# Will this change to a Trainium2 kernel pass its check?

The kernel runs 3 model parts in a row (starcoder3, gmlpb, pe) on the 8 cores of one Trainium2 chip. It is written with Tile and Bass and kept as a source tree under src/, which a build step joins into one file. The check builds it, runs it in the instruction-level simulator with the race detector on, and compares the outputs with a reference. The source before the change passes.

## The change

~~~diff
--- a/src/common/fold.py
+++ b/src/common/fold.py
@@ -1,23 +1,36 @@
-def fold(s, got, p, arrived, ring, extra=()):
-    pe, n, ident = s.pe, got.shape[2], s.c["ident"]
+from src.common.kit import ALU
+MIDDLE = 64
+def build(s):
+    pool, comb = s.pool, s.comb
+    mark = pool.mark(pool.e.memset(comb, 0.0))
+    t = comb[:, MIDDLE : MIDDLE + 16]
+    for r in range(8):
+        pool.wait(mark)
+        mark = pool.mark(pool.e.affine_select(out=t, in_=t, compare_op=ALU.not_equal, fill=1.0, base=-16 * r, pattern=[[-1, 16]], channel_multiplier=1))
+    s.m["comb"] = mark
+def window(s, i, rows):
+    return s.comb[:, MIDDLE - 16 * i : MIDDLE - 16 * i + rows]
+def fold(s, got, tiles, rows, arrived, ring, residual, ready):
+    pe, n = s.pe, got.shape[2]
     b, ps = ring.take(pe)
-    for lhsT, rhs, ready in extra:
-        pe.wait(ready)
-        pe.e.matmul(ps[:p, :n], lhsT=lhsT, rhs=rhs, start=lhsT is extra[0][0], stop=False)
+    o = ps[:rows, :n]
+    pe.wait(ready, s.m["comb"])
+    pe.e.matmul(o, lhsT=s.c["ident"][:rows, :rows], rhs=residual, start=True, stop=False)
     pe.wait(arrived)
-    for r in range(8):
-        last = pe.e.matmul(ps[:p, :n], lhsT=ident[:p, :p], rhs=got[:p, r], start=not extra and r == 0, stop=r == 7)
-    return b, ps[:p, :n], pe.mark(last)
-def fold_halves(s, got, p, n, arrived, ring, bias):
-    pe, ident = s.pe, s.c["ident"]
+    for i in tiles:
+        last = pe.e.matmul(o, lhsT=window(s, i, rows), rhs=got[:, i], start=False, stop=i == tiles[-1])
+    return b, o, pe.mark(last)
+def fold_halves(s, got, tiles, n, arrived, ring, bias):
+    pe, rows = s.pe, 16 * len(tiles)
     ones, row, ready = bias
     b, ps = ring.take(pe)
     pe.wait(ready)
     for h in range(2):
-        pe.e.matmul(ps[64 * h : 64 * h + p, :n], lhsT=ones, rhs=row[:, h * n : (h + 1) * n], start=True, stop=False)
+        pe.e.matmul(ps[64 * h : 64 * h + rows, :n], lhsT=ones[:, :rows], rhs=row[:, h * n : (h + 1) * n], start=True, stop=False)
     pe.wait(*arrived)
-    for r in range(8):
+    for i in tiles:
         for h in range(2):
-            last = pe.e.matmul(ps[64 * h : 64 * h + p, :n], lhsT=ident[:p, :p], rhs=got[:p, r, h * n : (h + 1) * n], start=False, stop=r == 7)
+            o = ps[64 * h : 64 * h + rows, :n]
+            last = pe.e.matmul(o, lhsT=window(s, i, rows), rhs=got[:, i, h * n : (h + 1) * n], start=False, stop=i == tiles[-1])
     return b, ps, pe.mark(last)
 
--- a/src/gmlp/order.py
+++ b/src/gmlp/order.py
@@ -9,7 +9,7 @@
         enter.norm_in(s, b, x, ready)
         fill(s, 2)
         if b == 0:
-            down.own(s, 0, 64, 80, s.down_ring, s.act)
+            down.own(s, 0, range(4, 5), s.down_ring, s.act)
         enter.turn(s, b, ring)
         enter.project(s, b, big)
         if b == 0:
--- a/src/pe/mlp.py
+++ b/src/pe/mlp.py
@@ -1,7 +1,7 @@
 from src.common.fold import fold_halves
 from src.common.kit import ALU, ACT
 from src.pe.config import N, T, D, TILES
-def up(s, ring, between):
+def up(s, ring):
     pe, act, dve, blocks = s.pe, s.act, s.dve, []
     for m in range(4):
         b, ps = ring.take(pe)
@@ -9,8 +9,6 @@
         for k in range(8):
             last = pe.e.matmul(ps[:, :T], lhsT=s.ew["w_up"][:, k, m * 128 : (m + 1) * 128], rhs=s.eh2[:, k], start=k == 0, stop=k == 7)
         blocks.append((b, ps[:, :T], pe.mark(last)))
-        if m == 1:
-            between()
     rstd, shift = s.espread[:, 0], s.espread[:, 1]
     dve.wait(*s.m["spread"], s.m["egw"])
     for m, (b, ps, done) in enumerate(blocks):
@@ -39,11 +37,11 @@
             mark = clock.mark(clock.e.copy(out, ps) if clock is s.act else clock.e.tensor_copy(out, ps))
             ring.give(b, mark)
             marks.append(mark)
-        s.m["egot", j] = s.exchange.scatter(f"edn{j}", s.egot[:48, :, j * 512 : (j + 1) * 512], s.epart[:, :, j * 512 : (j + 1) * 512], "R (S p) i f -> S (i p) R f", marks)
+        s.m["egot", j] = s.exchange.scatter(f"edn{j}", s.egot[:, :, j * 512 : (j + 1) * 512], s.epart[:, :, j * 512 : (j + 1) * 512], "R (S p) i f -> S (R p) i f", marks)
 def own(s, ring):
     dve, marks = s.dve, []
     bias = (s.c["ones"][96:97, :48], s.rows_c[96:97, :], s.m["ebd"])
-    b, ps, mark = fold_halves(s, s.egot[:48], 48, 512, [s.m["egot", 0], s.m["egot", 1]], ring, bias)
+    b, ps, mark = fold_halves(s, s.egot, range(TILES), 512, [s.m["egot", 0], s.m["egot", 1]], ring, bias)
     dve.wait(mark, s.m["els_m"], s.m["ex2s"], *s.m["down_over"])
     out = s.all2[:, :].rearrange("(i s p) f -> s i p f", s=8, p=16)
     for j in range(2):
--- a/src/pe/order.py
+++ b/src/pe/order.py
@@ -10,7 +10,7 @@
     enter.own_columns(s, s.pid["pool"])
     plan.store_y1(s)
     enter.normalise(s, [B(i) for i in (1, 2, 3, 4)])
-    for j in (1, 2, 3):
+    for j in (1, 2, 3, 4):
         down.send(s, j, after=s.m["all1", 0])
     big, small = B(1, 2), B(3, 4)
     sr, tr, mr = B(6, 7), B(3, 4), B(5)
@@ -19,7 +19,6 @@
     v = qkv.block(s, "w_v", big)
     qkv.evacuate(s, "w_q", q, big, small)
     qkv.evacuate(s, "w_v", v, big, small)
-    down.send(s, 4)
     for u in range(9):
         if u < 6:
             attend.scores(s, u, sr)
@@ -34,22 +33,24 @@
     attend.send(s)
     fill(s, 99)
     s.m["down_over"] = [(s.pe, s.pe.n)]
-    for j in (1, 2):
-        down.own(s, j, 0, 80, B(0, 5), s.act)
-    down.send_rows(s, 1)
+    own = lambda j: down.own(s, j, range(5), B(0), s.act)
+    own(1)
+    out.weight_sums(s, B(4))
     for t in range(3):
         out.tile(s, t, B(1, 2))
     out.send_stats(s)
     out.send_x2(s, B(3))
-    for j in (3, 4):
-        down.own(s, j, 0, 80, B(0, 5), s.act)
+    down.send(s, 5)
+    own(2)
+    down.send_rows(s, 1)
+    own(3)
+    out.statistics(s, [B(6), B(7)])
+    mlp.up(s, B(1, 2, 3, 4))
+    out.send_residual(s)
+    own(4)
     down.send_rows(s, 2)
-    down.send(s, 5, after=s.m["eh2"])
-    out.weight_sums(s, B(4))
-    mlp.up(s, B(1, 2, 3, 4), lambda: out.statistics(s, [B(6), B(7)]))
-    out.send_residual(s)
     mlp.down(s, B(4, 5, 6, 7))
-    down.own(s, 5, 0, 80, B(0), s.act)
+    own(5)
     down.send_rows(s, 3)
     mlp.own(s, B(1, 2))
 
--- a/src/pe/plan.py
+++ b/src/pe/plan.py
@@ -20,7 +20,7 @@
     s.ehid = a.take("ehid", [128, 4, T])
     s.ehn = Ring([a.take(f"ehn{i}", [128, 128]) for i in range(2)])
     s.ejunk = region(s, "F", 24 * 1024 + 1792).take("ejunk", [128, 128])
-    s.epart, s.egot, s.y2 = b.take("epart", [128, TILES, D]), b.take("egot", [128, 8, D]), b.take("y2", [48, D])
+    s.epart, s.egot, s.y2 = b.take("epart", [128, TILES, D]), b.take("egot", [128, TILES, D]), b.take("y2", [48, D])
     s.elm = region(s, "E", 28672).take("elm", [48, D])
     s.ebo = region(s, "F", 24 * 1024 + 1536).take("ebo", [1, 128])
     s.all2 = s.nc.dram_tensor("all2", [T, D], s.y2.dtype)
--- a/src/schedule.py
+++ b/src/schedule.py
@@ -31,9 +31,10 @@
     consts.place(s, g)
     vectors.place(s, g)
     s.cos, s.sin = g.take("cos", [128, 640]), g.take("sin", [128, 640])
+    s.comb = g.take("comb", [128, 144])
     s.eps, s.bq_scaled = g.take("eps", [128, 1], F32), g.take("bq_scaled", [128, 3], F32)
     s.ga, s.ba = g.take("ga", [128, 24]), g.take("ba", [128, 24])
-    early = s.early = region(s, "A")
+    early = s.early = region(s, "E")
     s.wide = [early.take(f"wide{i}", [128, 5, 128]) for i in range(2)]
     s.raw_tables = [early.take(n + "_raw", [128, 5, 64]) for n in ("cos", "sin")]
     first.place(s)
--- a/src/star/down.py
+++ b/src/star/down.py
@@ -10,10 +10,9 @@
     one = e.take("part1", [128, TILES, 1024])
     s.bd80 = region(s, "E").take("bd80", [80, D])
     s.part = [region(s, "E", 10240).take("part0", [128, TILES, 512]), one, e.take("part2", [128, TILES, 1536])]
-    s.got = [region(s, "G", s.xown_byte).take("got0", [80, 8, 512])]
-    s.got += [region(s, "D", 8192 * j).take(f"got{j + 1}", [80, 8, 512]) for j in range(3)]
-    s.got += [region(s, "E").take("got4", [80, 8, 512])]
-    s.got += [region(s, "B", 24576).take("got5", [80, 8, 512])]
+    s.got = [region(s, "G", s.xown_byte).take("got0", [128, TILES, 512])]
+    d = region(s, "D")
+    s.got += [d.take(f"got{j}", [128, TILES, 512]) for j in range(1, 6)]
     s.y0 = region(s, "C").take("y0", [80, D])
     s.all0 = [s.nc.dram_tensor(f"all0_{r}", [640, 512 * n], s.y0.dtype) for r, (_, n) in enumerate(ROWS)]
 def load(s, after):
@@ -48,19 +47,17 @@
     at = slice(512 * (j - first), 512 * (j - first) + 512)
     marks = [m for (jj, t), m in s.m["partial", g].items() if jj == j and t0 <= t < t0 + n]
     if (j, t0) == (0, 0):
-        marks.append(s.exchange.signal("free0", [s.m["residual_sent"], *s.m["h_read"]]))
-    if j == 4:
-        marks.append(s.exchange.signal("free4", s.m["part_sent", 1]))
-    out = s.got[j][16 * t0 : 16 * (t0 + n)]
-    mark = s.exchange.scatter(f"dn{j}_{t0}", out, s.part[g][:, t0 : t0 + n, at], "R (S p) i f -> S (i p) R f", [*marks, after])
+        marks.append(s.exchange.signal("free", [s.m["residual_sent"], *s.m["h_read"]]))
+    tiles = slice(t0, t0 + n)
+    mark = s.exchange.scatter(f"dn{j}_{t0}", s.got[j][:, tiles], s.part[g][:, tiles, at], "R (S p) i f -> S (R p) i f", [*marks, after])
     s.m.setdefault(("got", j), []).append(mark)
     s.m.setdefault(("part_sent", g), []).append(s.exchange.read)
-def own(s, j, first, last, ring, clock):
-    js = slice(j * 512, (j + 1) * 512)
-    res = (s.c["ident"][:last, :last], s.x2s.rearrange("p R f -> p (R f)")[:last, js], s.m["x2b"])
-    b, ps, mark = fold(s, s.got[j], last, s.m["got", j], ring, [res])
+def own(s, j, tiles, ring, clock):
+    js, first, rows = slice(j * 512, (j + 1) * 512), 16 * tiles[0], 16 * (tiles[-1] + 1)
+    res = s.x2s.rearrange("p R f -> p (R f)")[:rows, js]
+    b, ps, mark = fold(s, s.got[j], tiles, rows, s.m["got", j], ring, res, s.m["x2b"])
     clock.wait(mark)
-    out, src = s.y0[first:last, js], ps[first:last]
+    out, src = s.y0[first:rows, js], ps[first:]
     done = clock.mark(clock.e.copy(out, src) if clock is s.act else clock.e.tensor_copy(out, src))
     ring.give(b, done)
     s.m["folded", j] = mark
--- a/src/star/order.py
+++ b/src/star/order.py
@@ -1,4 +1,4 @@
-from src.common import consts, rope, vectors
+from src.common import consts, fold, rope, vectors
 from src.common.clock import Count
 from src.common.kit import ACT
 from src.gmlp import plan as gplan
@@ -14,6 +14,7 @@
     s.act.e.activation(s.ln_small[:, 0, 43:44], s.eps, ACT.Sqrt)
     vectors.load(s)
     consts.build(s)
+    fold.build(s)
     s.turn_ring = B(5, 6, 7)
     first.stats(s, 0)
     first.sums_on_act(s, 2)
@@ -136,7 +137,7 @@
     fill(s, 1)
     down.send(s, 0, 4, 1)
     fill(s, 2)
-    down.own(s, 0, 0, 64, s.down_ring, s.act)
+    down.own(s, 0, range(4), s.down_ring, s.act)
 def fill(s, n):
     for _ in range(n):
         j, t = next(s.bulk, (None, None))
~~~

## Review

The change replaces an identity fold by a comb window, moves s.early to region E, packs got1 to got5 in region D and reorders src/pe/order.py. Which files does src/ hold, so that each side of these changes can be located?

~~~text
$ wc -l src/*
    1 src/NAME
  206 src/build.py
   33 src/common/arena.py
   21 src/common/banks.py
   41 src/common/clock.py
   26 src/common/consts.py
   63 src/common/exchange.py
   22 src/common/fold.py
    7 src/common/kit.py
   62 src/common/norm.py
   14 src/common/plan.py
   41 src/common/rope.py
   40 src/common/softmax.py
   19 src/common/state.py
   20 src/common/stream.py
   34 src/common/vectors.py
    2 src/gmlp/config.py
   59 src/gmlp/enter.py
   64 src/gmlp/gate.py
   41 src/gmlp/order.py
   48 src/gmlp/plan.py
   17 src/gmlp/pos.py
   17 src/main.py
   34 src/pe/attend.py
    5 src/pe/config.py
   37 src/pe/enter.py
   55 src/pe/mlp.py
   54 src/pe/order.py
   61 src/pe/out.py
   53 src/pe/plan.py
   40 src/pe/qkv.py
   65 src/schedule.py
   60 src/star/attend.py
    7 src/star/config.py
   72 src/star/down.py
   89 src/star/first.py
   38 src/star/norm2.py
  145 src/star/order.py
   37 src/star/out.py
  101 src/star/qkv.py
   23 src/star/up.py
 1874 total
~~~

The listing gave 41 files, among them src/schedule.py with 65 lines. Where does src/schedule.py place region G, the early tiles and the other shared regions, and in which order does it run the phases?

~~~text
$ cat -n src/schedule.py | sed -n '1,65p'
1	from contextlib import ExitStack
2	from src.common import consts, vectors
3	from src.common.banks import Banks
4	from src.common.kit import F32
5	from src.common.plan import region
6	from src.common.state import State
7	from src.gmlp import order as gmlp
8	from src.gmlp import plan as gplan
9	from src.pe import order as pe
10	from src.pe import plan as eplan
11	from src.star import attend, down, first, norm2, out, qkv, up
12	from src.star import order as star
13	def run(tc, ins, outs):
14	    with ExitStack() as stack:
15	        s = State(tc, ins, stack)
16	        s.banks = Banks(s.arena)
17	        nc = tc.nc
18	        s.pid = {n: e.partition_id() for n, e in (("sp", nc.sync), ("pool", nc.gpsimd), ("dve", nc.vector), ("act", nc.scalar))}
19	        place(s)
20	        done = {}
21	        with tc.tile_critical(name="all", done=done):
22	            star.front(s)
23	            star.back(s)
24	            gmlp.run(s)
25	            pe.run(s)
26	            finish(s, done)
27	        with tc.If(s.pid["sp"] == 0):
28	            store(tc.nc, s, outs)
29	def place(s):
30	    g = s.g = region(s, "G")
31	    consts.place(s, g)
32	    vectors.place(s, g)
33	    s.cos, s.sin = g.take("cos", [128, 640]), g.take("sin", [128, 640])
34	    s.eps, s.bq_scaled = g.take("eps", [128, 1], F32), g.take("bq_scaled", [128, 3], F32)
35	    s.ga, s.ba = g.take("ga", [128, 24]), g.take("ba", [128, 24])
36	    early = s.early = region(s, "A")
37	    s.wide = [early.take(f"wide{i}", [128, 5, 128]) for i in range(2)]
38	    s.raw_tables = [early.take(n + "_raw", [128, 5, 64]) for n in ("cos", "sin")]
39	    first.place(s)
40	    out.place(s)
41	    norm2.place(s)
42	    s.q_byte = g.at_ - g.first
43	    qkv.place(s)
44	    up.place(s)
45	    attend.place(s)
46	    down.place(s)
47	    gplan.place(s)
48	    eplan.place(s)
49	def finish(s, done):
50	    s.pool.wait(*s.exchange.last)
51	    s.pool.mark(s.pool.e.nop())
52	    shown = {"all2": s.all2, "out1": s.out1, **{("all0", r): t for r, t in enumerate(s.all0)}}
53	    for key, t in shown.items():
54	        count, n = s.m[key]
55	        done[count.sem, n] = [t[:, :]]
56	    rest = [t[:] for t in s.arena.placed]
57	    for e in (s.pe, s.act, s.dve, s.pool):
58	        done[e.sem, e.n] = []
59	    done[s.act.sem, s.act.n] = rest + [b[:] for b in s.arena.banks]
60	def store(nc, s, outs):
61	    for r, (f, n) in enumerate(down.ROWS):
62	        nc.sync.dma_start(out=outs[0][:, f * 512 : (f + n) * 512], in_=s.all0[r][:, :])
63	        if r == 0:
64	            nc.sync.dma_start(out=outs[1], in_=s.out1[:, :])
65	    nc.sync.dma_start(out=outs[2], in_=s.all2[:, :])
~~~

The change moves s.early to region E and packs got1 to got5 in region D, and src/schedule.py line 5 takes region from src/common/plan.py. What are the sizes and bases of the regions?

~~~text
$ cat -n src/common/plan.py | sed -n '1,14p'
1	from src.common.arena import Region
2	from src.common.kit import KB
3	SPANS = {
4	    "G": (0, 30),
5	    "A": (30, 66),
6	    "B": (66, 102),
7	    "C": (102, 120),
8	    "D": (120, 150),
9	    "E": (150, 180),
10	    "F": (180, 206),
11	}
12	def region(s, span, first=0, last=None):
13	    a, b = SPANS[span]
14	    return Region(s.arena, a * KB + first, a * KB + last if last else b * KB)
~~~

The change rewrites the scatter patterns and renames the signal free0 to free while it removes free4. How does src/common/exchange.py order a remote write after the readers on other cores?

~~~text
$ cat -n src/common/exchange.py | sed -n '1,63p'
1	from concourse.replica_groups import CoreAddress, get_dma_mask_from_physical, logical_to_physical_core_id
2	from src.common.clock import Count
3	ALL = [list(range(8))]
4	LANES = 6
5	ROOT_TOTAL = 96
6	class Exchange:
7	    def __init__(self, tc, pool):
8	        self.tc, self.pool, self.n = tc, pool, 0
9	        self.lanes = [Count(tc, f"sent{i}") for i in range(LANES)]
10	        self.last = [None] * LANES
11	    def _lane(self):
12	        i = self.n % LANES
13	        self.n += 1
14	        self.pool.wait(self.last[i])
15	        return i, self.lanes[i]
16	    def _send(self, name, out, in_, after, sizes, **form):
17	        arrived = Count(self.tc, "x_" + name)
18	        barrier = {} if self.n else dict(bir_kernel_barrier=ALL)
19	        i, lane = self._lane()
20	        self.pool.wait(*after)
21	        self.pool.e.remote_dma_broadcast_einops(out, in_, arrived.sem, lane.sem, sizes=sizes or None, **form, **barrier)
22	        self.last[i] = self.read = lane.expect(self.pool.e.remote_dma_broadcast_local_sem_inc)
23	        return arrived.expect(16)
24	    def signal(self, name, after=()):
25	        arrived = Count(self.tc, "x_" + name)
26	        i, lane = self._lane()
27	        self.pool.wait(*after)
28	        ins = self.pool.e.remote_sem_update_broadcast(arrived.sem, lane.sem).ins
29	        self.last[i] = lane.expect(ins.local_sem_inc())
30	        return arrived.expect(ins.remote_sem_inc())
31	    def gather(self, name, out, in_, pattern, after=(), **sizes):
32	        return self._send(name, out, in_, after, sizes, repeat=pattern)
33	    def scatter(self, name, out, in_, pattern, after=(), **sizes):
34	        return self._send(name, out, in_, after, sizes, rearrange=pattern)
35	    def to_root(self, name, out_of, in_, after=()):
36	        return self._direct(name, lambda rank: [(0, out_of(rank), in_)], 16, ROOT_TOTAL, after)
37	    def to_group(self, name, parts_of, after=()):
38	        near = lambda rank: [(4 * (rank // 4) + r, out, in_) for out, in_ in parts_of(rank) for r in range(4)]
39	        n = 16 * len(near(0))
40	        return self._direct(name, near, n, n, after)
41	    def _direct(self, name, sends_of, most, total, after):
42	        arrived = Count(self.tc, "x_" + name)
43	        i, lane = self._lane()
44	        self.pool.wait(*after)
45	        local, arrivals = {}, [0] * 8
46	        for arm in self.pool.e.switch_core_id():
47	            rank, base = arm.logical % 8, arm.logical - arm.logical % 8
48	            engines = 0
49	            for to, out, in_ in sends_of(rank):
50	                phys = logical_to_physical_core_id(base + to, arm.node_id_4)
51	                peer, mask = CoreAddress.from_physical(phys), get_dma_mask_from_physical(arm.pa.phys, phys)
52	                self.pool.e.remote_dma(out, in_, arrived.sem, lane.sem, peer.pnc, peer.rid, mask)
53	                engines += mask.bit_count()
54	                if rank not in local:
55	                    arrivals[to] += mask.bit_count()
56	            local[rank] = engines
57	            if engines < most:
58	                self.pool.e.nop().then_inc(lane.sem, most - engines)
59	            if total == ROOT_TOTAL and rank:
60	                self.pool.e.nop().then_inc(arrived.sem, total)
61	        assert all(a == total or not a for a in arrivals), arrivals
62	        self.last[i] = self.read = lane.expect(most)
63	        return arrived.expect(total)
~~~

src/schedule.py runs star.front, star.back, gmlp.run, pe.run and finish inside one critical block. In which order does src/star/order.py load and exchange, and where would fold.build(s) stand in it?

~~~text
$ cat -n src/star/order.py | sed -n '1,80p'
1	from src.common import consts, rope, vectors
2	from src.common.clock import Count
3	from src.common.kit import ACT
4	from src.gmlp import plan as gplan
5	from src.pe import plan as eplan
6	from src.star import attend, down, first, norm2, out, qkv, up
7	from src.star.config import N
8	def front(s):
9	    B = s.banks.ring
10	    s.m["eps"] = s.dve.mark(s.dve.e.memset(s.eps, 1e-5))
11	    first.load_first(s)
12	    _small_loads(s)
13	    s.act.wait(s.m["eps"])
14	    s.act.e.activation(s.ln_small[:, 0, 43:44], s.eps, ACT.Sqrt)
15	    vectors.load(s)
16	    consts.build(s)
17	    s.turn_ring = B(5, 6, 7)
18	    first.stats(s, 0)
19	    first.sums_on_act(s, 2)
20	    first.normalise(s, 0)
21	    first.stats(s, 1)
22	    first.turn(s, 0)
23	    first.load_rest(s)
24	    first.normalise(s, 1)
25	    first.stats_from_sums(s, 2)
26	    first.normalise(s, 2)
27	    first.turn(s, 1)
28	    first.turn(s, 2)
29	    qkv.own_weights(s)
30	    first.gain(s, 0)
31	    accs = [B(j).take(s.pe) for j in range(4)]
32	    for k in range(24):
33	        qkv.chunk(s, 0, k, accs)
34	        if k == 0:
35	            first.stats(s, 3)
36	        if k == 4:
37	            first.normalise(s, 3)
38	            first.turn(s, 3)
39	            first.stats(s, 4)
40	        if k == 12:
41	            first.normalise(s, 4)
42	            first.turn(s, 4)
43	            vectors.turn(s, s.turn_ring)
44	            qkv.scale_bias(s)
45	        if k == 16:
46	            s.m["tables"] = rope.tables(s, s.raw_tables, s.m["tables_raw"], 5, 64, True, s.wide, s.turn_ring, (s.cos, s.sin))
47	    out.load(s, s.pid["sp"])
48	    up.load(s, 0, 12, [*s.m["tables"], (s.dve, s.m["xn", 4][1])])
49	    s.m["rows_gone"] = [(s.dve, s.dve.n), (s.pe, s.pe.n)]
50	    first.gain(s, 1, 4)
51	    qkv.send_kv(s, 0, *accs[3], B(3))
52	    for j in range(3):
53	        qkv.evacuate(s, 0, j, *accs[j], B(j))
54	        qkv.rotate(s, 0, j, s.turn_ring)
55	    accs = B(0, 1)
56	    s.score_ring, s.flip_ring, s.mix_ring = B(2, 3, 4), B(5, 6), B(7)
57	    qkv.send_kv(s, 1, *next(qkv.block(s, 1, None, accs)), accs)
58	    for part in qkv.block(s, 1, 0, accs):
59	        pass
60	    up.load(s, 12, 24, [s.m["kv_all", 0], s.m["kv_all", 1]])
61	    qkv.evacuate(s, 1, 0, *part, accs)
62	    qkv.rotate(s, 1, 0, s.flip_ring)
63	    qkv.receive_kv(s, 0)
64	    qkv.rotate(s, 0, None, s.flip_ring)
65	    qkv.turn_v(s, (0, 1, 2), s.flip_ring)
66	    units = _units(s)
67	    for j in (1, 2):
68	        for part in qkv.block(s, 1, j, accs):
69	            next(units)
70	        qkv.evacuate(s, 1, j, *part, accs)
71	        qkv.rotate(s, 1, j, s.flip_ring)
72	    qkv.receive_kv(s, 1)
73	    qkv.rotate(s, 1, None, s.flip_ring)
74	    qkv.turn_v(s, (3, 4), s.flip_ring)
75	    s.attention = units
76	def _small_loads(s):
77	    raw = Count(s.tc, "tables_raw")
78	    for t, n in ((s.ga, "g_a"), (s.ba, "b_a")):
79	        raw.add(s.act.e.dma_start(out=t, in_=s.ins[N + n].rearrange("(p k) -> p k", p=128)), 16)
80	    for t, n in zip(s.raw_tables, ("cos", "sin")):
~~~

src/schedule.py line 39 calls first.place with the early tiles of region A, and the change puts these into E. Which tiles does src/star/first.py place, and in which regions?

~~~text
$ cat -n src/star/first.py | sed -n '1,80p'
1	from src.common.banks import half
2	from src.common.clock import Ring
3	from src.common.kit import BF, F32, ALU, ACT
4	from src.common.plan import region
5	from src.star.config import N, TILES, D
6	def place(s):
7	    f, b, d = region(s, "F"), region(s, "B"), region(s, "D")
8	    s.x = Ring([f.take(f"xin{i}", [128, D]) for i in range(4)])
9	    s.wq = b.take("wq", [128, 24, 384])
10	    s.wk, s.wv = s.early.take("wk", [128, 24, 32]), s.early.take("wv", [128, 24, 32])
11	    s.hT = (d.take("hTa", [128, 24, 384]), d.take("hTb", [128, 24, 256]))
12	    s.ln_junk = region(s, "D", 18432).take("ln_junk", [128, D])
13	    s.ln_small = s.early.take("ln_small", [128, TILES, 44], F32)
14	def load_first(s):
15	    s.m["x"], s.m["wq"] = {}, []
16	    for t in range(3):
17	        _load_x(s, t)
18	    by_partition = lambda n: s.ins[N + n].rearrange("(p k) n -> p k n", p=128)
19	    s.m["wkv"] = [s.stream.load(t, by_partition(n)) for t, n in ((s.wk, "w_k"), (s.wv, "w_v"))]
20	    _load_wq(s, 0)
21	def load_rest(s):
22	    _load_x(s, 3)
23	    _load_wq(s, 1)
24	    _load_x(s, 4)
25	    _load_wq(s, 2)
26	    _load_wq(s, 3)
27	def _load_wq(s, g):
28	    k = slice(6 * g, 6 * g + 6)
29	    s.m["wq"] += [s.stream.load(s.wq[:, k], s.ins[N + "w_q"].rearrange("(p k) n -> p k n", p=128)[:, k])] * 6
30	def _load_x(s, t):
31	    i, slot, free = s.x.open()
32	    cuts = (0, D // 2, D) if t == 0 else (0, D)
33	    src = s.ins[N + "x"][t * 128 : (t + 1) * 128, :]
34	    s.m["x"][t] = (i, slot, [s.stream.load(slot[:, a:b], src[:, a:b], free) for a, b in zip(cuts, cuts[1:])])
35	def stats(s, t):
36	    dve, act, (_, x, loaded), sm = s.dve, s.act, s.m["x"][t], s.ln_small[:, t]
37	    for k in range(6):
38	        dve.wait(loaded[-1] if k > 2 else loaded[0])
39	        last = dve.e.bn_stats(sm[:, 6 * k : 6 * k + 6], x[:, k * 512 : (k + 1) * 512])
40	    dve.wait(dve.mark(last))
41	    mv = dve.mark(dve.e.bn_aggr(sm[:, 36:38], sm[:, 0:36].rearrange("p (a b) -> p a b", b=6)))
42	    act.wait(mv, s.m["eps"])
43	    s.m["ln_sd", t] = act.mark(act.e.activation(sm[:, 38:39], sm[:, 37:38], ACT.Sqrt, bias=s.eps, scale=1.0))
44	def sums_on_act(s, t):
45	    act, (_, x, loaded), sm = s.act, s.m["x"][t], s.ln_small[:, t]
46	    act.wait(*loaded)
47	    act.wait(act.mark(act.e.activation(s.ln_junk, x, ACT.Copy, accum_out=sm[:, 40:41])))
48	    s.m["ln_sums"] = act.mark(act.e.activation(s.ln_junk, x, ACT.Square, accum_out=sm[:, 41:42]))
49	def stats_from_sums(s, t):
50	    dve, act, sm = s.dve, s.act, s.ln_small[:, t]
51	    dve.wait(s.m["ln_sums"])
52	    dve.wait(dve.mark(dve.e.tensor_scalar(sm[:, 36:38], sm[:, 40:42], 1.0 / D, None, ALU.mult)))
53	    minus_var = dve.mark(dve.e.scalar_tensor_tensor(sm[:, 42:43], sm[:, 36:37], sm[:, 36:37], sm[:, 37:38], ALU.mult, ALU.subtract))
54	    act.wait(minus_var)
55	    s.m["ln_sd", t] = act.mark(act.e.activation(sm[:, 38:39], sm[:, 42:43], ACT.Sqrt, bias=s.eps, scale=-1.0))
56	def normalise(s, t):
57	    dve, (i, x, _), sm = s.dve, s.m["x"][t], s.ln_small[:, t]
58	    dve.wait(s.m["ln_sd", t])
59	    dve.wait(dve.mark(dve.e.reciprocal(sm[:, 39:40], sm[:, 38:39])))
60	    for piece in range(3):
61	        c = x[:, piece * 1024 : (piece + 1) * 1024]
62	        s.m["xn", t] = dve.mark(dve.e.tensor_scalar(c, c, sm[:, 36:37], sm[:, 39:40], ALU.subtract, ALU.mult))
63	def turn(s, t):
64	    i, x, _ = s.m["x"][t]
65	    for piece in range(3):
66	        last = _turn(s, t, piece, x.rearrange("p (q k) -> p k q", k=24), s.m["xn", t])
67	    s.x.give(i, last)
68	def _turn(s, t, piece, x, ready):
69	    b, ps = s.turn_ring.take(s.pe)
70	    s.pe.wait(ready, s.m["ident"])
71	    for k in range(8):
72	        last = s.pe.e.transpose(half(ps)[:, k * 128 : (k + 1) * 128], x[:, piece * 8 + k], s.c["ident"])
73	    done = s.pe.mark(last)
74	    p, c = (0, t) if t < 3 else (1, t - 3)
75	    out = s.hT[p][:, piece * 8 : piece * 8 + 8, c * 128 : (c + 1) * 128]
76	    clock = s.dve if piece == 2 and t in (1, 2) else s.act
77	    clock.wait(done, s.m["ln_sums"])
78	    src = half(ps).rearrange("p (k t) -> p k t", k=8)
79	    copied = clock.mark(clock.e.copy(out, src) if clock is s.act else clock.e.tensor_copy(out, src))
80	    s.turn_ring.give(b, copied)
~~~

The source of src/star/first.py puts wk, wv and ln_small into s.early at lines 10 and 13. Which tiles does src/star/qkv.py place, and who reads wk and wv in what order?

~~~text
$ cat -n src/star/qkv.py | sed -n '1,75p'
1	from src.common import rope
2	from src.common.banks import half
3	from src.common.clock import Ring
4	from src.common.kit import F32, ALU, ACT
5	from src.common.plan import region
6	from src.common.vectors import col
7	from src.star.config import N, SCALE, T, PASSES
8	def place(s):
9	    g = s.g
10	    s.q, s.k, s.vT, s.v = (g.take(n, sh) for n, sh in (("q", [128, 3, T]), ("k", [128, T]), ("vT", [128, T]), ("v", [128, 5, 128])))
11	    at = g.at_ - g.first
12	    s.rope_s = Ring([g.take(f"rope_s{i}", [128, 384]) for i in range(4)])
13	    s.rope_a, s.rope_b = (Ring([g.take(f"rope_{n}{i}", [128, 384]) for i in range(2)]) for n in "ab")
14	    s.x2s = region(s, "G", at).take("x2s", [80, 8, 384])
15	    c = region(s, "B", 18432)
16	    s.wkv_own = c.take("wkv_own", [128, 24, 64])
17	    s.kv_own = [c.take(f"kv_own{p}", [128, n // 2]) for p, (_, n) in enumerate(PASSES)]
18	    s.kv_all = [c.take(f"kv_all{p}", [128, 2, 2, n // 2]) for p, (_, n) in enumerate(PASSES)]
19	def own_weights(s):
20	    s.dve.wait(*s.m["wkv"])
21	    for i, w in enumerate((s.wk, s.wv)):
22	        s.m["wkv_own"] = s.dve.mark(s.dve.e.tensor_copy(s.wkv_own[:, :, 32 * i : 32 * i + 32], w))
23	def _kv(s, p, k, ps):
24	    n = PASSES[p][1] // 2
25	    w = s.wkv_own[:, k]
26	    for h in range(2):
27	        last = s.pe.e.matmul(ps[64 * h : 64 * h + 64, :n], lhsT=w, rhs=s.hT[p][:, k, h * n : (h + 1) * n], start=k == 0, stop=k == 23)
28	    return last
29	def chunk(s, p, k, accs):
30	    pe = s.pe
31	    pe.wait(s.m["h", p][k], s.m["wkv_own"], s.m["wq"][k])
32	    n = PASSES[p][1]
33	    last = _kv(s, p, k, accs[3][1])
34	    if k == 23:
35	        s.m["kv", p] = pe.mark(last)
36	    for j in range(3):
37	        last = pe.e.matmul(accs[j][1][:, :n], lhsT=s.wq[:, k, j * 128 : (j + 1) * 128], rhs=s.hT[p][:, k], start=k == 0, stop=k == 23)
38	        if k == 23:
39	            s.m["acc", p, j] = pe.mark(last)
40	def block(s, p, j, ring):
41	    pe = s.pe
42	    n = PASSES[p][1]
43	    i, ps = ring.take(pe)
44	    for k in range(24):
45	        pe.wait(s.m["h", p][k])
46	        if j is None:
47	            last = _kv(s, p, k, ps)
48	        else:
49	            last = pe.e.matmul(ps[:, :n], lhsT=s.wq[:, k, j * 128 : (j + 1) * 128], rhs=s.hT[p][:, k], start=k == 0, stop=k == 23)
50	        if j is not None and k % 8 == 7 and k < 23:
51	            yield
52	    s.m[("kv", p) if j is None else ("acc", p, j)] = pe.mark(last)
53	    yield i, ps
54	def send_kv(s, p, i, ps, ring):
55	    n = PASSES[p][1] // 2
56	    s.dve.wait(s.m["kv", p])
57	    mark = s.dve.mark(s.dve.e.tensor_copy(s.kv_own[p], ps[:, :n]))
58	    ring.give(i, mark)
59	    def parts_of(rank):
60	        to = slice(32 * (rank % 4), 32 * (rank % 4) + 32)
61	        return [(s.kv_all[p][to, v, h], s.kv_own[p][64 * h + 32 * v : 64 * h + 32 * v + 32, :]) for v in range(2) for h in range(2)]
62	    s.m["kv_all", p] = s.exchange.to_group(f"kv{p}", parts_of, [mark])
63	    s.m["kv_read", p] = s.exchange.read
64	def receive_kv(s, p):
65	    act, (t0, n) = s.act, PASSES[p]
66	    act.wait(s.m["kv_all", p], s.m["vec"])
67	    whole = s.kv_all[p].rearrange("p v h t -> p v (h t)")
68	    slot, k = s.rope_s.take(act)
69	    mark = act.mark(act.e.activation(k[:, :n], whole[:, 0], ACT.Identity, bias=col(s, N + "b_k"), scale=1.0))
70	    s.m["raw_qk", p, None] = (slot, k, mark)
71	    s.m["vT", p] = act.mark(act.e.activation(s.vT[:, t0 : t0 + n], whole[:, 1], ACT.Identity, bias=col(s, N + "b_v"), scale=1.0))
72	def evacuate(s, p, j, i, ps, ring):
73	    n, act = PASSES[p][1], s.act
74	    act.wait(s.m["acc", p, j], s.m["vec"])
75	    slot, q = s.rope_s.take(act)
~~~

The star attention phase lies between the early tiles and the down tiles. Which tiles does src/star/attend.py place, and which regions do they use with what waits?

~~~text
$ cat -n src/star/attend.py | sed -n '1,60p'
1	from src.common import softmax
2	from src.common.clock import Ring
3	from src.common.plan import region
4	from src.star.config import TILES
5	UNITS = [(t, h) for t in range(TILES) for h in range(3)]
6	def place(s):
7	    f = region(s, "F")
8	    s.soft = softmax.rings(f, "sm", 512)
9	    s.pT = Ring([f.take(f"pT{i}", [128, 4, 3, 128]) for i in range(2)])
10	    s.mix = [f.take(f"mix{t}", [128, 3, 128]) for t in range(TILES)]
11	    e = region(s, "E")
12	    s.mixall = [e.take(f"mixall{t}", [128, 8, 3, 128]) for t in range(TILES)]
13	    s.m["mix_read"] = []
14	def span(t):
15	    first = 0 if t < 4 else 1
16	    return first, t + 1 - first
17	def scores(s, u, ring):
18	    t, h = UNITS[u]
19	    r0, nb = span(t)
20	    n, pe = nb * 128, s.pe
21	    b, ps = ring.take(pe)
22	    need = [s.m["qk", p, j] for p in range(1 if t < 3 else 2) for j in (None, h)]
23	    pe.wait(*need, s.m["diag"], s.m["edge"], s.m["ident"])
24	    pe.e.matmul(ps[:, :n], lhsT=s.q[:, h, t * 128 : (t + 1) * 128], rhs=s.k[:, r0 * 128 : r0 * 128 + n], start=True, stop=False)
25	    if t >= 3:
26	        pe.e.matmul(ps[:, :128], lhsT=s.c["ident"], rhs=s.c["edge"], start=False, stop=False)
27	    last = pe.e.matmul(ps[:, n - 128 : n], lhsT=s.c["ident"], rhs=s.c["diag"], start=False, stop=True)
28	    s.m["s", u] = (b, ps, n, pe.mark(last))
29	def soften(s, u, ring):
30	    b, ps, n, mark = s.m["s", u]
31	    if u == 0:
32	        for e in (s.dve, s.act):
33	            e.wait(s.m["rows_gone"])
34	    s.m["p", u] = softmax.rows(s, b, ps, n, mark, ring, s.soft, s.dve)
35	def turn(s, u, ring):
36	    t, h = UNITS[u]
37	    clock = s.dve if u % 2 and t < 3 else s.act
38	    if h == 0:
39	        s.pT_now, s.m["pT"] = s.pT.open(), []
40	    i, pT, credit = s.pT_now
41	    clock.wait(*credit)
42	    nb = span(t)[1]
43	    s.m["pT"].append(softmax.turn(s, *s.m["p", u], nb, pT[:, :nb, h], ring, clock, s.soft))
44	def product(s, t, ring):
45	    r0, nb = span(t)
46	    pe = s.pe
47	    slot, pT, _ = s.pT_now
48	    b, ps = ring.take(pe)
49	    pe.wait(*s.m["pT"], *(s.m["v", r0 + k] for k in range(nb)))
50	    for k in range(nb):
51	        last = pe.e.matmul(ps[:, :384], lhsT=s.v[:, r0 + k], rhs=pT[:, k], start=k == 0, stop=k == nb - 1)
52	    done = pe.mark(last)
53	    s.pT.give(slot, done)
54	    s.dve.wait(done)
55	    mark = s.dve.mark(s.dve.e.tensor_copy(s.mix[t], ps[:, :384].rearrange("p (h t) -> p h t", h=3)))
56	    ring.give(b, mark)
57	    s.m["mix", t] = mark
58	def send(s, t):
59	    s.m["mixall", t] = s.exchange.gather(f"mix{t}", s.mixall[t], s.mix[t], "R p h t -> S p R h t", [s.m["mix", t]])
60	    s.m["mix_read"].append(s.exchange.read)
~~~

Which regions do the tiles in src/gmlp/plan.py take, and which marks do their loads wait on?

~~~text
$ cat -n src/gmlp/plan.py | sed -n '1,48p'
1	from src.common.kit import BF, F32, rows
2	from src.common.plan import region
3	from src.gmlp.config import N
4	def place(s):
5	    f, c, a = region(s, "F"), region(s, "C", 6144), region(s, "A")
6	    s.win = [f.take("win0", [128, 4, 3072]), a.take("win1", [128, 4, 3072])]
7	    s.wout = [c.take("wout0", [128, 12, 512]), a.take("wout1", [128, 12, 512])]
8	    d = region(s, "D")
9	    s.wpos_raw = d.take("wpos_raw", [128, 4, 512])
10	    old = region(s, "G", s.xown_byte)
11	    s.posT = [old.take(f"posT{b}", [128, 4, 512]) for b in (0, 1)]
12	    s.gX = d.take("gX", [64, 512], F32)
13	    s.gxn, s.ghT = d.take("gxn", [64, 512]), d.take("ghT", [128, 4, 64])
14	    s.uv = d.take("uv", [128, 1536])
15	    s.sv, s.mixed = d.take("sv", [128, 4, 192]), d.take("mixed", [128, 4, 192])
16	    s.gate, s.gpT = d.take("gate", [64, 8, 192]), d.take("gpT", [128, 12, 64])
17	    s.gs = [d.take(f"gs{b}", [128, 192]) for b in (0, 1)]
18	    s.bs = [d.take(f"bs{b}", [128, 192]) for b in (0, 1)]
19	    s.rows_a, s.rows_c = d.take("rows_a", [128, 1024]), region(s, "D", 28672).take("rows_c", [128, 1024])
20	    s.y1 = region(s, "D", 27648).take("y1", [64, 512])
21	    s.gsm, s.gtmp = d.take("gsm", [128, 48], F32), d.take("gtmp", [64, 512], F32)
22	    s.bin_rows, s.bout_rows = [s.rows_a, s.rows_c], [s.rows_a[96:97, :512], s.rows_a[96:97, 512:]]
23	def load_first(s, after):
24	    st, ins = s.stream, s.ins
25	    s.m["win", 0] = st.slices(s.win[0], rows(ins[N + "w_in0"]), 1, after)
26	    s.m["wout", 0] = st.slices(s.wout[0], rows(ins[N + "w_out0"]), 6)
27	def _rows(s, out, b):
28	    return [s.stream.load(out[32 * i : 32 * i + 1, :], b[i * 1024 : (i + 1) * 1024].unsqueeze(0)) for i in range(3)]
29	def load_second(s, up_over, quiet):
30	    st, ins = s.stream, s.ins
31	    s.sp.wait(*up_over)
32	    s.m["bin", 0] = _rows(s, s.rows_a, ins[N + "b_in0"])
33	    s.sp.wait(*quiet)
34	    s.m["wpos", 0] = st.load(s.wpos_raw, rows(ins[N + "w_pos0"]))
35	    s.m["bout"] = [st.load(s.bout_rows[b], ins[N + f"b_out{b}"].unsqueeze(0)) for b in (0, 1)]
36	    s.m["gsbs"] = []
37	    for b in (0, 1):
38	        s.m["gsbs"] += [st.load(s.gs[b], ins[N + f"g_s{b}"].partition_broadcast(128)), st.load(s.bs[b], ins[N + f"b_s{b}"].partition_broadcast(128))]
39	    load_win1(s, (0, 1), None)
40	def load_win1(s, ks, after):
41	    s.sp.wait(after)
42	    w = rows(s.ins[N + "w_in1"])
43	    for k in ks:
44	        s.m.setdefault(("win", 1), []).append(s.stream.load(s.win[1][:, k : k + 1], w[:, k : k + 1]))
45	def load_rest1(s):
46	    s.m["bin", 1] = _rows(s, s.rows_c, s.ins[N + "b_in1"])
47	    s.m["wpos", 1] = s.stream.load(s.wpos_raw, rows(s.ins[N + "w_pos1"]), s.m["pos_turned", 0])
48	    s.m["wout", 1] = s.stream.slices(s.wout[1], rows(s.ins[N + "w_out1"]), 6)
~~~

The reads placed mixall at E 0 (src/star/attend.py line 12, a gather in line 59 with destination S) where s.early now lies, while kv goes to groups of four (src/common/exchange.py line 38). Which exchanges, signals and barriers does src hold that could order cores across groups?

~~~text
$ grep -rnE 'exchange\.|barrier|to_group|Exchange\(' src
src/pe/mlp.py:42:        s.m["egot", j] = s.exchange.scatter(f"edn{j}", s.egot[:48, :, j * 512 : (j + 1) * 512], s.epart[:, :, j * 512 : (j + 1) * 512], "R (S p) i f -> S (i p) R f", marks)
src/pe/mlp.py:55:    s.m["all2"] = s.exchange.to_root("y2", lambda rank: out[rank], s.y2, marks)
src/pe/attend.py:34:    s.m["emixall"] = s.exchange.gather("emix", s.emixall, s.emix, "R p t -> S p R t", [s.m["emix", h] for h in (0, 1)])
src/pe/out.py:25:    s.m["est"] = s.exchange.gather("est", s.egot_st, s.est, "R p i t -> S p R i t", [s.m["ex2", t] for t in range(TILES)])
src/pe/out.py:27:    s.m["ex2s"] = s.exchange.scatter("ex2", s.ex2s, s.ex2, "R (S p) i f -> S (i p) R f", [s.m["ex2", t] for t in range(TILES)])
src/pe/out.py:39:    s.m["eh2"] = s.exchange.gather("eh", s.eh2, s.ehown, "R p t -> S p R t", [mark])
src/schedule.py:50:    s.pool.wait(*s.exchange.last)
src/common/state.py:17:        self.exchange = Exchange(tc, self.pool)
src/common/exchange.py:18:        barrier = {} if self.n else dict(bir_kernel_barrier=ALL)
src/common/exchange.py:21:        self.pool.e.remote_dma_broadcast_einops(out, in_, arrived.sem, lane.sem, sizes=sizes or None, **form, **barrier)
src/common/exchange.py:37:    def to_group(self, name, parts_of, after=()):
src/gmlp/gate.py:30:    s.m["gate"] = s.exchange.scatter(f"gate{b}", s.gate, s.mixed, "R (S p) i f -> S (i p) R f", marks)
src/gmlp/gate.py:31:    s.m["mixed_free"] = [s.exchange.read]
src/gmlp/gate.py:64:        s.m["all1", first] = s.exchange.gather(f"y1_{first}", out, in_, "R (i p) f -> S (R p) i f", [ready], p=16)
src/gmlp/enter.py:58:    s.m["sv"] = s.exchange.scatter(f"sv{b}", s.sv, v, "R (i p) (S f) -> S (R p) i f", [done], p=16)
src/gmlp/enter.py:59:    s.m["v_sent"] = s.exchange.read
src/star/down.py:23:    s.m["x2s"] = s.exchange.scatter("x2", s.x2s, s.x2, "R (S p) i f -> S (i p) R f", [s.m["x2", t] for t in range(TILES)])
src/star/down.py:24:    s.m["residual_sent"] = s.exchange.read
src/star/down.py:51:        marks.append(s.exchange.signal("free0", [s.m["residual_sent"], *s.m["h_read"]]))
src/star/down.py:53:        marks.append(s.exchange.signal("free4", s.m["part_sent", 1]))
src/star/down.py:55:    mark = s.exchange.scatter(f"dn{j}_{t0}", out, s.part[g][:, t0 : t0 + n, at], "R (S p) i f -> S (i p) R f", [*marks, after])
src/star/down.py:57:    s.m.setdefault(("part_sent", g), []).append(s.exchange.read)
src/star/down.py:72:    s.m["all0", r] = s.exchange.to_root(f"y0_{r}", lambda rank: out[rank], s.y0[:, f * 512 : (f + w) * 512], ready)
src/star/norm2.py:17:    s.m["stats", t] = s.exchange.gather(f"st{t}", s.norm_got[t], s.norm_st[:, t], "R p t -> S p R t", [s.m["x2", t]])
src/star/norm2.py:37:    s.m["h2", t] = s.exchange.gather(f"h{t}", s.h2[:, t], s.hown[t], "R p h t -> S p R h t", [mark])
src/star/norm2.py:38:    s.m["h_read"] = [*s.m.get("h_read", []), s.exchange.read]
src/star/attend.py:59:    s.m["mixall", t] = s.exchange.gather(f"mix{t}", s.mixall[t], s.mix[t], "R p h t -> S p R h t", [s.m["mix", t]])
src/star/attend.py:60:    s.m["mix_read"].append(s.exchange.read)
src/star/qkv.py:62:    s.m["kv_all", p] = s.exchange.to_group(f"kv{p}", parts_of, [mark])
src/star/qkv.py:63:    s.m["kv_read", p] = s.exchange.read
~~~

down.send 1 to 4 now wait on s.m all1 0 before remote writes into D, where src/gmlp/plan.py lines 9 to 21 place tiles up to 24256, and y1 and rows_c from 27648 on. Does gate.send in src/gmlp/gate.py make all1 imply that every core has finished these tiles?

~~~text
$ cat -n src/gmlp/gate.py | sed -n '1,64p'
1	from src.common.banks import half
2	from src.common.kit import ALU, ACT
3	from src.common.vectors import col
4	from src.gmlp.config import N, P
5	def mix(s, b, ring):
6	    dve, pe, act = s.dve, s.pe, s.act
7	    full = [128, 4, 192]
8	    dve.wait(s.m["sv"], *s.m["gsbs"])
9	    dve.wait(dve.mark(dve.e.tensor_tensor(s.sv, s.sv, s.gs[b].unsqueeze(1).to_broadcast(full), ALU.mult)))
10	    ready = dve.mark(dve.e.tensor_tensor(s.sv, s.sv, s.bs[b].unsqueeze(1).to_broadcast(full), ALU.add))
11	    pe.wait(ready, *s.m["posT", b])
12	    marks = []
13	    for two in range(2):
14	        i, ps = ring.take(pe)
15	        for p in (2 * two, 2 * two + 1):
16	            o = ps[:, 192 * (p % 2) : 192 * (p % 2) + 192]
17	            for r in range(4):
18	                last = pe.e.matmul(o, lhsT=s.posT[b][:, r, p * 128 : (p + 1) * 128], rhs=s.sv[:, r], start=r == 0, stop=r == 3)
19	        done = pe.mark(last)
20	        clock = dve if two else act
21	        clock.wait(done, *s.m.get("mixed_free", []))
22	        for p in (2 * two, 2 * two + 1):
23	            o, bias = ps[:, 192 * (p % 2) : 192 * (p % 2) + 192], col(s, N + f"b_pos{b}", p)
24	            if clock is act:
25	                mark = act.mark(act.e.activation(s.mixed[:, p], o, ACT.Identity, bias=bias, scale=1.0))
26	            else:
27	                mark = dve.mark(dve.e.tensor_scalar(s.mixed[:, p], o, bias, None, ALU.add))
28	        ring.give(i, mark)
29	        marks.append(mark)
30	    s.m["gate"] = s.exchange.scatter(f"gate{b}", s.gate, s.mixed, "R (S p) i f -> S (i p) R f", marks)
31	    s.m["mixed_free"] = [s.exchange.read]
32	def leave(s, b, ring, x, out):
33	    dve, pe, act = s.dve, s.pe, s.act
34	    u, gate, thirds = s.uv[:P, :], s.gate.rearrange("p R f -> p (R f)"), []
35	    dve.wait(s.m["gate"], s.m["gelu"])
36	    for j in range(3):
37	        c = slice(512 * j, 512 * j + 512)
38	        mark = dve.mark(dve.e.tensor_tensor(u[:, c], u[:, c], gate[:, c], ALU.mult))
39	        i, ps = ring.take(pe)
40	        pe.wait(mark)
41	        for k in range(4):
42	            last = pe.e.transpose(half(ps)[:, k * 64 : (k + 1) * 64], u[:, (4 * j + k) * 128 : (4 * j + k + 1) * 128], s.c["ident"][:P, :P])
43	        done = pe.mark(last)
44	        act.wait(done)
45	        thirds.append(act.mark(act.e.copy(s.gpT[:, 4 * j : 4 * j + 4], half(ps)[:, :256].rearrange("p (k t) -> p k t", k=4))))
46	        ring.give(i, thirds[-1])
47	    s.m["uv_free"] = [done, s.m["v_sent"]]
48	    i, ps = ring.take(pe)
49	    pe.wait(s.m["wout", b], s.m["bout"])
50	    pe.e.matmul(ps[:P, :], lhsT=s.c["ones"][96:97, :P], rhs=s.bout_rows[b], start=True, stop=False)
51	    for k in range(12):
52	        pe.wait(thirds[k // 4])
53	        o = ps[64 * (k % 2) : 64 * (k % 2) + 64, :]
54	        last = pe.e.matmul(o, lhsT=s.gpT[:, k], rhs=s.wout[b][:, k], start=k == 1, stop=k >= 10)
55	    done = pe.mark(last)
56	    dve.wait(done)
57	    dve.wait(dve.mark(dve.e.tensor_tensor(s.gtmp, ps[:P, :], x, ALU.add)))
58	    mark = dve.mark(dve.e.tensor_tensor(out, s.gtmp, ps[P:, :], ALU.add))
59	    ring.give(i, mark)
60	    return mark
61	def send(s, ready):
62	    for first, n in ((0, 3), (3, 1)):
63	        out, in_ = s.all1[:, first : first + n], s.y1[16 * first : 16 * (first + n)]
64	        s.m["all1", first] = s.exchange.gather(f"y1_{first}", out, in_, "R (i p) f -> S (R p) i f", [ready], p=16)
~~~

src/common/rope.py builds the tables on src/star/order.py line 46 from raw_tables and wide, both in s.early. Which engines read and write wide and raw, and what does rope.tables return as its marks?

~~~text
$ cat -n src/common/rope.py | sed -n '1,41p'
1	from src.common.banks import half
2	from src.common.kit import ALU
3	def tables(s, raws, loaded, tiles, width, twice, wides, ring, outs):
4	    dve, pe, act, marks = s.dve, s.pe, s.act, []
5	    dve.wait(loaded)
6	    for raw, w in zip(raws, wides):
7	        if twice:
8	            parts = [w[:, :, h * width : (h + 1) * width] for h in range(2)]
9	        else:
10	            v = w.rearrange("p t (h c two) -> p t h c two", h=2, two=2)
11	            parts = [v[:, :, h, :, e] for h in range(2) for e in range(2)]
12	        for part in parts:
13	            mark = dve.mark(dve.e.tensor_copy(part, raw))
14	        marks.append(mark)
15	    for w, out, mark in zip(wides, outs, list(marks)):
16	        b, ps = ring.take(pe)
17	        pe.wait(mark, s.m["ident"])
18	        for t in range(tiles):
19	            last = pe.e.transpose(half(ps)[:, t * 128 : (t + 1) * 128], w[:, t], s.c["ident"])
20	        act.wait(pe.mark(last))
21	        src = half(ps)[:, : tiles * 128].rearrange("f (t p) -> f t p", t=tiles)
22	        marks.append(act.mark(act.e.copy(out.rearrange("f (p t) -> f t p", t=tiles), src)))
23	        ring.give(b, marks[-1])
24	    return marks
25	def apply(s, rot, rot_ready, q, ready, cos, sin, tables, out, ring, temps):
26	    dve, pe, n = s.dve, s.pe, q.shape[1]
27	    b, ps = ring.take(pe)
28	    pe.wait(ready, rot_ready)
29	    turned = pe.mark(pe.e.matmul(ps[:, :n], lhsT=rot, rhs=q, start=True, stop=True))
30	    i, a = temps[0].take(dve)
31	    dve.wait(ready, *tables)
32	    m1 = dve.mark(dve.e.tensor_tensor(a[:, :n], q, cos, ALU.mult))
33	    j, c = temps[1].take(dve)
34	    dve.wait(turned)
35	    m2 = dve.mark(dve.e.tensor_tensor(c[:, :n], ps[:, :n], sin, ALU.mult))
36	    ring.give(b, m2)
37	    dve.wait(m1, m2)
38	    done = dve.mark(dve.e.tensor_tensor(out, a[:, :n], c[:, :n], ALU.add))
39	    temps[0].give(i, done)
40	    temps[1].give(j, done)
41	    return done
~~~

The early tiles now share E with mixall, which other cores write after a kv exchange inside a group of four. D holds got1 to got5 below y1, and the remote mixall write is the open one. Does the check report a race?

## Verdict

1. The change moves s.early (wide, raw tables, wk, wv, ln_small) from A to E, adds comb to G and puts got1 to got5 in D.
2. D: got1 to got5 end at 5 x 5120 = 25600, below y1 at 27648. Sends 1 to 4 wait on all1 0 (gate.py 61 to 64), and send 5 follows on the same pool queue. That all1 0 covers every core was not worked through fully.
3. Comb windows give row 16i + p mod 16, matching the new scatter pattern.
4. E: the early tiles fill bytes 0 to 7792. mixall0 takes 0 to 6144 and mixall1 6144 to 12288 (attend.py 11 to 12).
5. Now the gather of attend.py 59 writes mixall on all eight cores. Its sender waits on kv from its group of four (exchange.py 38); the first exchange is a direct send, so line 18 adds no barrier. Nothing read orders the other group's reads of wide, wk, wv and ln_small before that write. This weighs most: likely a data race.

Forecast: data race.

## The check

~~~text
tile_stack_starcoder3_gmlpb_pe.py: 39 modules, 1719 lines
E   concourse.bass_interp.WorkerRaceCondition: Worker process crashed during simulation: 1 (exit code 1), 2 (exit code 1), 3 (exit code 1), 4 (exit code 1), 5 (exit code 1), 6 (exit code 1), 7 (exit code 1), 8 (exit code 1)
E   Worker 1 raised bass_rust.RaceCondition: Multi-core race on timed_kernel/mixall0_193: prior op issued by core 0, current op issued by core 5 (detected on core 0)
E   WRITE(timed_kernel/mixall0_193) without proper synchronization with prior op READ(timed_kernel/wk_126) which is core 0 DVE instruction #32, but this WRITE is only synchronized with core 0 DVE instructions through #0.
E   Prior Instruction I-558 : DVE TensorCopy wait:S[lane5]>=16 out=[dt.bfloat16@timed_kernel/wkv_own_169_set:[[1536, 128], [64, 24], [1, 32]]] in=[dt.bfloat16@timed_kernel/wk_126_set:[[768, 128], [1, 768]]]  update:S[dve]++1 layer=timed_kernel
E   Current Instruction I-18648 :  PL RemoteDMABroadcastHostgenTriggerAnt wait:S[dve]>=88 out=[dt.bfloat16@timed_kernel/mixall0_193_set:[[3072, 128], [1, 3072]]] in=[dt.bfloat16@timed_kernel/mix0_188_set:[[384, 128], [1, 384]]] contiguous_bytes=768 remote_sem=126 remote_sem_name=x_mix0 local_sem_update=SyncUpdate(sync_type='semaphore', id=118, ant_name='sent2', update_mode='sem-add-imm', update_value=16, update_reg=None) src_stride_d=0 src_stride_i=262144 src_stride_j=0 dst_stride_s=768 dst_stride_i=262144 dst_stride_j=0 dim_i=128 dim_j=1 dst_shared=False cce=0 cce_dtype=0 replica_group_size=8 port_peer_only=False  layer=timed_kernel
E   Prior READ AP: PhysicalAccessPattern(ap=[[768, 128], [1, 768]], offset=0, dtype=dt.bfloat16, dynamic_ap_info=None, memref='timed_kernel/wk_126', memsetref='timed_kernel/wk_126_set', shape_register=None, bass_ap=None)
E   Current WRITE AP: PhysicalAccessPattern(ap=[[3072, 128], [1, 384]], offset=1920, dtype=dt.bfloat16, dynamic_ap_info=None, memref='timed_kernel/mixall0_193', memsetref='timed_kernel/mixall0_193_set', shape_register=None, bass_ap=None)
E   Shadow view of prior READ:36
E   Shadow view of current WRITE:742
E   Prior Instruction Traceback:
E     File "test_sim_stack_starcoder3_gmlpb_pe.py", line 1161, in test_tile_stack_starcoder3_gmlpb_pe
E       _rtest()
E     File "test_sim_stack_starcoder3_gmlpb_pe.py", line 867, in test_tile_stack_starcoder3_gmlpb_pe
E       _ret = tile_stack_starcoder3_gmlpb_pe_kernel(tc, ins, outs)
E     File "src/main.py:17, in tile_stack_starcoder3_gmlpb_pe_kernel
E       schedule__run(tc, {k: whole(v) for k, v in ins.items()}, [whole(o) for o in outs])
E     File "src/schedule.py:22, in schedule__run
E       star_order__front(s)
E     File "src/star/order.py:30, in star_order__front
E       star_qkv__own_weights(s)
E     File "src/star/qkv.py:22, in star_qkv__own_weights
E       s.m["wkv_own"] = s.dve.mark(s.dve.e.tensor_copy(s.wkv_own[:, :, 32 * i : 32 * i + 32], w))
E   Current Instruction Traceback:
E     File "test_sim_stack_starcoder3_gmlpb_pe.py", line 1161, in test_tile_stack_starcoder3_gmlpb_pe
E       _rtest()
E     File "test_sim_stack_starcoder3_gmlpb_pe.py", line 867, in test_tile_stack_starcoder3_gmlpb_pe
E       _ret = tile_stack_starcoder3_gmlpb_pe_kernel(tc, ins, outs)
E     File "src/main.py:17, in tile_stack_starcoder3_gmlpb_pe_kernel
E       schedule__run(tc, {k: whole(v) for k, v in ins.items()}, [whole(o) for o in outs])
E     File "src/schedule.py:22, in schedule__run
E       star_order__front(s)
E     File "src/star/order.py:70, in star_order__front
E       next(units)
E     File "src/star/order.py:90, in star_order___units
E       star_attend__send(s, (u - 5) // 3)
E     File "src/star/attend.py:59, in star_attend__send
E       s.m["mixall", t] = s.exchange.gather(f"mix{t}", s.mixall[t], s.mix[t], "R p h t -> S p R h t", [s.m["mix", t]])
E     File "src/common/exchange.py:32, in gather
E       return self._send(name, out, in_, after, sizes, repeat=pattern)
E     File "src/common/exchange.py:21, in _send
E       self.pool.e.remote_dma_broadcast_einops(out, in_, arrived.sem, lane.sem, sizes=sizes or None, **form, **barrier)
E     File "concourse/bass.py", line 830, in remote_dma_broadcast_einops
E   (The other workers' errors are in this exception's `raised`, and on stderr.)
1 failed
~~~

## Finding the cause

The check reported a race on mixall0 with the DVE read of wk, both in E. The s.early line of src/schedule.py is the likely cause. Do the other workers name mixall0 too, or is some other tile among the reports?

~~~text
$ grep -rnE 'raised|without proper synchronization|RaceCondition|Multi-core race' check.log
31:bass_rust.RaceCondition: Multi-core race on timed_kernel/mixall0_193: prior op issued by core 0, current op issued by core 5 (detected on core 0)
97:bass_rust.RaceCondition: Multi-core race on timed_kernel/mixall0_193: prior op issued by core 1, current op issued by core 5 (detected on core 1)
163:bass_rust.RaceCondition: Multi-core race on timed_kernel/mixall0_193: prior op issued by core 2, current op issued by core 5 (detected on core 2)
229:bass_rust.RaceCondition: Multi-core race on timed_kernel/mixall0_193: prior op issued by core 5, current op issued by core 0 (detected on core 5)
295:bass_rust.RaceCondition: Multi-core race on timed_kernel/mixall0_193: prior op issued by core 4, current op issued by core 0 (detected on core 4)
361:bass_rust.RaceCondition: Multi-core race on timed_kernel/mixall0_193: prior op issued by core 6, current op issued by core 0 (detected on core 6)
427:bass_rust.RaceCondition: Multi-core race on timed_kernel/mixall0_193: prior op issued by core 3, current op issued by core 5 (detected on core 3)
493:bass_rust.RaceCondition: Multi-core race on timed_kernel/mixall0_193: prior op issued by core 7, current op issued by core 0 (detected on core 7)
557:E   concourse.bass_interp.WorkerRaceCondition: Worker process crashed during simulation: 1 (exit code 1), 2 (exit code 1), 3 (exit code 1), 4 (exit code 1), 5 (exit code 1), 6 (exit code 1), 7 (exit code 1), 8 (exit code 1)
558:E   Worker 1 raised bass_rust.RaceCondition: Multi-core race on timed_kernel/mixall0_193: prior op issued by core 0, current op issued by core 5 (detected on core 0)
559:E   WRITE(timed_kernel/mixall0_193) without proper synchronization with prior op READ(timed_kernel/wk_126) which is core 0 DVE instruction #32, but this WRITE is only synchronized with core 0 DVE instructions through #0.
606:E   (The other workers' errors are in this exception's `raised`, and on stderr.)
~~~

In the changed tree, s.early is to be seen in src/schedule.py, whose line carries the move to E. Which text do lines 29 to 49 hold now?

~~~text
$ cat -n src/schedule.py | sed -n '29,49p'
29	def place(s):
30	    g = s.g = region(s, "G")
31	    consts.place(s, g)
32	    vectors.place(s, g)
33	    s.cos, s.sin = g.take("cos", [128, 640]), g.take("sin", [128, 640])
34	    s.comb = g.take("comb", [128, 144])
35	    s.eps, s.bq_scaled = g.take("eps", [128, 1], F32), g.take("bq_scaled", [128, 3], F32)
36	    s.ga, s.ba = g.take("ga", [128, 24]), g.take("ba", [128, 24])
37	    early = s.early = region(s, "E")
38	    s.wide = [early.take(f"wide{i}", [128, 5, 128]) for i in range(2)]
39	    s.raw_tables = [early.take(n + "_raw", [128, 5, 64]) for n in ("cos", "sin")]
40	    first.place(s)
41	    out.place(s)
42	    norm2.place(s)
43	    s.q_byte = g.at_ - g.first
44	    qkv.place(s)
45	    up.place(s)
46	    attend.place(s)
47	    down.place(s)
48	    gplan.place(s)
49	    eplan.place(s)
~~~

The move back to A would put the early tiles under wu again, which up.load fills. Which waits and tile does src/star/up.py use for that load?

~~~text
$ cat -n src/star/up.py | sed -n '1,23p'
1	from src.common.kit import ACT, rows
2	from src.common.plan import region
3	from src.common.vectors import col
4	from src.star.config import N, CHUNKS, T
5	def place(s):
6	    s.wu = region(s, "A").take("wu", [128, 24, 768])
7	    q = region(s, "G", s.q_byte)
8	    s.hid = q.take("hid", [128, 6, T])
9	def load(s, first, last, after):
10	    s.m["wu"] = [*s.m.get("wu", []), *s.stream.slices(s.wu[:, first:last], rows(s.ins[N + "w_up"])[:, first:last], 4, after)]
11	def block(s, c, m, ring):
12	    f, n = CHUNKS[c]
13	    t0, w = f * 128, n * 128
14	    pe, act = s.pe, s.act
15	    b, ps = ring.take(pe)
16	    pe.wait(*(s.m["h2", t] for t in range(f, f + n)))
17	    for k in range(24):
18	        pe.wait(s.m["wu"][k])
19	        last = pe.e.matmul(ps[:, :w], lhsT=s.wu[:, k, m * 128 : (m + 1) * 128], rhs=s.h2[:, f : f + n, k // 3, k % 3], start=k == 0, stop=k == 23)
20	    done = pe.mark(last)
21	    act.wait(done)
22	    s.m["hid", c] = act.mark(act.e.activation(s.hid[:, m, t0 : t0 + w], ps[:, :w], ACT.Gelu_apprx_tanh, bias=col(s, N + "b_up", m), scale=1.0))
23	    ring.give(b, s.m["hid", c])
~~~

All workers printed in check.log name mixall0 as written by a core of the other group of four; worker 1's message gives the read of wk. src/star/up.py line 6 shows wu at the start of A, loaded after tables and xn 4 on src/star/order.py line 48. Does placing s.early in A remove the reported race?

The message names a remote write to mixall0 by core 5 and a DVE read of wk on core 0; cores 4 to 7 report core 0 as the writer. src/star/attend.py lines 11 and 12 place mixall0 at bytes 0 to 6144 of E, and line 37 of src/schedule.py, as changed, puts wide0 (0 to 1280) and wk (3840 to 5376) there. The gather on attend.py line 59 goes to every core, yet its sender waits on kv from its own group of four only (src/common/exchange.py line 38), and the printed clock is 0. In A wu lies over them, loaded locally by src/star/order.py line 48 after the tables marks.

~~~diff
--- a/src/schedule.py
+++ b/src/schedule.py
@@ -34,7 +34,7 @@
     s.comb = g.take("comb", [128, 144])
     s.eps, s.bq_scaled = g.take("eps", [128, 1], F32), g.take("bq_scaled", [128, 3], F32)
     s.ga, s.ba = g.take("ga", [128, 24]), g.take("ba", [128, 24])
-    early = s.early = region(s, "E")
+    early = s.early = region(s, "A")
     s.wide = [early.take(f"wide{i}", [128, 5, 128]) for i in range(2)]
     s.raw_tables = [early.take(n + "_raw", [128, 5, 64]) for n in ("cos", "sin")]
     first.place(s)
~~~

The reported mixall0 race should be gone, since E holds no tile before mixall and wu in A is loaded locally after the early readers. The check likely passes, with the comb fold, the D placement of got1 to got5 and the reordered sends kept; the pe reorder remains the least examined part.

~~~text
tile_stack_starcoder3_gmlpb_pe.py: 39 modules, 1719 lines
Relative error of output 0 in the simulator: 5.228e-03
Relative error of output 1 in the simulator: 7.730e-03
Relative error of output 2 in the simulator: 8.410e-03
1 passed
~~~

## Why

The change moved s.early in src/schedule.py from region A to E, which put wide0 and wk, among others, under mixall0 (src/star/attend.py). The gather in attend.py line 59 writes mixall0 on all eight cores, while to_group in src/common/exchange.py sends kv within a group of four. All eight workers reported a race on mixall0 with a writer from the other group: core 5 on cores 0 to 3, core 0 on cores 4 to 7. Worker 1's message names the DVE read of wk on core 0, with the write synchronized with that engine only through #0. Putting s.early back in A, with the rest kept, passed.

In these runs the early tiles held under wu, loaded by each core itself after its tables marks, and failed under mixall0, written from the other group without an order after core 0's read of wk.

Read before the verdict: src/schedule.py:1-65, src/common/plan.py:1-14, src/common/exchange.py:1-63, src/star/order.py:1-80, src/star/first.py:1-80, src/star/qkv.py:1-75, src/star/attend.py:1-60, src/gmlp/plan.py:1-48, src/gmlp/gate.py:1-64, src/common/rope.py:1-41.
